# Will this change to a Trainium2 kernel pass its check?

The kernel runs 3 model parts in a row (fastc, vitl, phimoe) on the 8 cores of one Trainium2 chip. It is written with Tile and Bass and kept as a source tree under src/, which a build step joins into one file. The check builds it, runs it in the instruction-level simulator with the race detector on, and compares the outputs with a reference. The source before the change passes.

## The change

~~~diff
--- a/src/common/norms.py
+++ b/src/common/norms.py
@@ -42,44 +42,46 @@
     return list(range(tiles)) if alone else [k for j in range(half) for k in (half + j, j)]
 class Turner:
     def __init__(self, m, done, home, rows, p=None):
-        self.m, self.done, self.home, self.rows, self.p, self.free = m, done, home, rows, p or slice(0, 128), [None, None]
+        self.m, self.done, self.home, self.rows, self.p, self.free = m, done, home, rows, p or slice(0, 128), {}
         self.pitch = self.p.stop - self.p.start
-    def flip(self, src, tiles, xn=None):
+    def flip(self, src, tiles, xn=None, first=6):
         m, half, ticks = self.m, tiles // 2, []
         for i in range(2):
-            m.pe.wait(xn, self.free[i])
+            m.pe.wait(xn, self.free.get(first + i))
             for j in range(half):
-                to = m.arena.bank16(6 + i)[:, j * self.pitch : (j + 1) * self.pitch]
+                to = m.arena.bank16(first + i)[:, j * self.pitch : (j + 1) * self.pitch]
                 t = m.nc.tensor.transpose(to, src(i * half + j), m.const.ident[self.p, self.p])
             ticks.append(m.pe.did(t))
-        self.flipped = ticks
-        return ticks
-    def _bank(self, i, half):
-        return self.m.arena.bank16(6 + i)[:, 0 : half * self.pitch].rearrange("p (k t) -> p k t", t=self.pitch)
-    def plain(self, out, tiles, cols=None):
-        m, half, ticks, cols = self.m, tiles // 2, [], cols or slice(0, self.rows)
+        self.flipped = first, ticks
+        self.done.at(ticks[1], m.arena.pairs[first // 2])
+        return self.flipped
+    def _bank(self, b, half):
+        return self.m.arena.bank16(b)[:, 0 : half * self.pitch].rearrange("p (k t) -> p k t", t=self.pitch)
+    def _read(self, b, tick):
+        self.free[b] = tick
+        self.done.at(tick, self.m.arena.pairs[b // 2], self.home)
+    def plain(self, out, tiles, of=None):
+        m, half, ticks, (first, flipped) = self.m, tiles // 2, [], of or self.flipped
         for i, line in enumerate((m.act, m.dve)):
-            line.wait(self.flipped[i])
-            src, dst = self._bank(i, half)[:, :, cols], out[:, i * half : (i + 1) * half, :]
-            self.free[i] = line.did(m.nc.scalar.copy(out=dst, in_=src) if i == 0 else m.nc.vector.tensor_copy(out=dst, in_=src))
-            ticks += [self.free[i]] * half
-            self.done.at(self.free[i], m.arena.pairs[3], self.home)
+            line.wait(flipped[i])
+            src, dst = self._bank(first + i, half)[:, :, 0 : self.rows], out[:, i * half : (i + 1) * half, :]
+            t = line.did(m.nc.scalar.copy(out=dst, in_=src) if i == 0 else m.nc.vector.tensor_copy(out=dst, in_=src))
+            self._read(first + i, t)
+            ticks += [t] * half
         return ticks
     def scaled(self, out, tiles, gain, bias, func=ACT.Identity, alone=False):
-        m, half, ticks = self.m, tiles // 2, []
+        m, half, ticks, (first, flipped) = self.m, tiles // 2, [], self.flipped
         for i in range(2):
             by_act = i == 0 or alone or func != ACT.Identity
             line = m.act if by_act else m.dve
-            line.wait(self.flipped[i])
+            line.wait(flipped[i])
             for j in range(half):
-                k, src = i * half + j, self._bank(i, half)[:, j, 0 : self.rows]
+                k, src = i * half + j, self._bank(first + i, half)[:, j, 0 : self.rows]
                 if by_act:
                     t = m.nc.scalar.activation(out=out[:, k, :], in_=src, func=func, scale=gain(k), bias=bias(k))
                 else:
                     t = m.nc.vector.tensor_scalar(out[:, k, :], src, gain(k), bias(k), ALU.mult, ALU.add)
                 ticks.append(line.did(t))
-            self.free[i] = ticks[-1]
-            self.done.at(ticks[-1], m.arena.pairs[3], self.home)
-        self.done.at(self.flipped[1], m.arena.pairs[3])
+            self._read(first + i, ticks[-1])
         return ticks
 
--- a/src/common/warm.py
+++ b/src/common/warm.py
@@ -1,10 +1,10 @@
 def idle_matmul(m, out):
     pick = m.const.pick[:, :, :].rearrange("p j c -> p (j c)")
     return m.nc.tensor.matmul(out, lhsT=m.const.ident[:, :], rhs=pick[:, 0:512], start=True, stop=True)
-def stay_warm(m, n, free=None):
+def stay_warm(m, n, free=None, bank=0):
     m.pe.wait(free)
-    keep_warm(m, n - 1)
-    m.pe.did(idle_matmul(m, m.arena.bank(0)))
+    keep_warm(m, n - 1, bank)
+    m.pe.did(idle_matmul(m, m.arena.bank(bank)))
 def keep_warm(m, n, bank=0):
     for _ in range(n):
         idle_matmul(m, m.arena.bank(bank))
--- a/src/fastc/attend.py
+++ b/src/fastc/attend.py
@@ -36,7 +36,7 @@
         m.pe.wait(rest, zero)
         a = Attention(m, 0.125, *items(m, f), f.rinv, m.const.tops)
         a.play(ORDER)
-        stay_warm(m, 8, a.pair_free[0])
+        stay_warm(m, 12, a.pair_free[0])
         m.act.did(nc.scalar.activation(out=f.rinv[:, 3:4], in_=m.const.half[0:ROWS, 0:1], func=m.fn.Silu))
         done.pe = [f.qT, f.kT, f.rest, f.V, m.const.tops, m.const.minus, m.const.ident, m.const.pick, *f.PT, *m.arena.pairs]
         done.act = [f.qT, f.rinv, m.const.half, *f.PT, *m.arena.pairs[2:]]
--- a/src/fastc/conv.py
+++ b/src/fastc/conv.py
@@ -4,21 +4,20 @@
 from src.common.norms import Turner, in_turn
 from src.common.warm import keep_warm, stay_warm
 from src.fastc.config import EPS, GROUPS, HALO, ROWS, TAPS, WINDOW
-def project(m, f, done, key, w, hT, order):
+def project(m, f, done, key, w, hT, order, bank):
     nc, pe, dve, made = m.nc, m.pe, m.dve, []
     for g in range(GROUPS):
-        add_row(m, m.arena.bank(4 + g)[0:ROWS, :], *f.row(key), ROWS)
+        add_row(m, m.arena.bank(bank + g)[0:ROWS, :], *f.row(key), ROWS)
     for g in range(GROUPS):
-        ps, ticks = m.arena.bank(4 + g)[0:ROWS, :], hT(g)
+        ps, ticks = m.arena.bank(bank + g)[0:ROWS, :], hT(g)
         for n, k in enumerate(order):
             pe.wait(ticks[k])
             last = nc.tensor.matmul(ps, lhsT=f.hT[:, g, k, :], rhs=w[:, k, :], start=False, stop=n == 3)
         made.append(pe.did(last))
     def add(g):
         dve.wait(made[g])
-        t = dve.did(nc.vector.tensor_tensor(f.x[:, g, :], m.arena.bank(4 + g)[0:ROWS, :], f.x[:, g, :], ALU.add))
-        if key == "b_pw2":
-            done.at(t, m.arena.pairs[2])
+        t = dve.did(nc.vector.tensor_tensor(f.x[:, g, :], m.arena.bank(bank + g)[0:ROWS, :], f.x[:, g, :], ALU.add))
+        done.at(t, m.arena.pairs[bank // 2])
         return f.x[:, g, :], t
     out = f.norm.norm_both(m, [lambda: add(0), lambda: add(1)], EPS)
     for g in range(GROUPS if key == "b_pw2" else 0):
@@ -55,16 +54,20 @@
         turner = Turner(m, done, f.hT, ROWS)
         for c in (slice(0, HALO), slice(HALO + WINDOW, 224)):
             zero = pool.did(nc.gpsimd.memset(f.u[:, :, c], 0.0))
+        mix_block = lambda g: lambda k: f.mix_got[:, g, 128 * k : 128 * k + 128]
+        mixT = {}
         def turned_mix(g):
-            turner.flip(lambda k: f.mix_got[:, g, 128 * k : 128 * k + 128], 4)
-            return turner.plain(f.hT[:, g, :, :], 4)
-        xn = project(m, f, done, "b_o", f.wo, turned_mix, in_turn(4))
+            if g == 0:
+                of = [turner.flip(mix_block(j), 4, first=first) for j, first in enumerate((6, 0))]
+                mixT.update((j, turner.plain(f.hT[:, j, :, :], 4, of[j])) for j in range(GROUPS))
+            return mixT[g]
+        xn = project(m, f, done, "b_o", f.wo, turned_mix, in_turn(4), 4)
         done.at(pe.now(), f.wo)
-        keep_warm(m, 7)
+        keep_warm(m, 6)
         hT = []
         for g in range(GROUPS):
             turner.flip(xn_block(g), 4, xn[g])
-            keep_warm(m, 3 if g else 6)
+            keep_warm(m, 2 if g else 6)
             hT.append(turner.scaled(f.hT[:, g, :, :], 4, lambda k: f.cols("g_c", k), lambda k: f.cols("b_c", k), alone=g == 0))
         made = gates = gated(m, f, hT)
         done.at(act.now(), f.gate, m.arena.pairs[0])
@@ -79,20 +82,18 @@
                     last = nc.tensor.matmul(ps, lhsT=f.u[:, t, c : c + 128], rhs=f.diag[:, t, j, :], start=j == 0, stop=j == TAPS - 1)
             conved.append((m.arena.bank(4 + g)[0:ROWS, :], pe.did(last)))
         xn = s.norm_both(m, [lambda: conved[0], lambda: conved[1]], EPS)
-        keep_warm(m, 4)
         def turned_dw(g):
             turner.flip(xn_block(g), 4, xn[g])
             keep_warm(m, 2, 3)
             return turner.scaled(f.hT[:, g, :, :], 4, lambda k: f.cols("g_dw", k), lambda k: f.cols("b_dw", k), ACT.Silu)
         done.at(pe.now(), f.u)
         done.at(gates, f.gate, f.u, m.arena.pairs[1])
-        pe.wait(xn[1])
-        project(m, f, done, "b_pw2", f.pw2, turned_dw, range(4))
+        project(m, f, done, "b_pw2", f.pw2, turned_dw, range(4), 0)
         done.at(pe.now(), f.hT)
-        stay_warm(m, 7)
+        stay_warm(m, 4, bank=2)
         done.pe = [f.mix_got, m.const.ident, m.const.pick, f.rows, f.pw1, f.diag, f.pw2, *m.arena.pairs[0:3]]
         done.act = [f.late.cols]
-        done.dve = [f.x, *s.own(), f.late.cols, f.mask]
+        done.dve = [f.x, *s.own(), f.late.cols, f.mask, m.arena.pairs[2]]
         done.pool = [s.rstd, s.mv, m.const.half]
         done.at(zero, f.u)
 
~~~

## Review

The change moves PSUM banks and the warm-up matmuls of the fastc convolution part and rewrites Turner in src/common/norms.py. What does the conv file do as a whole, and which waits and done records surround the changed lines?

~~~text
$ cat -n src/fastc/conv.py | sed -n '1,80p'
1	from src.common.consts import add_row
2	from src.common.engines import Banks, section
3	from src.common.names import ACT, ALU
4	from src.common.norms import Turner, in_turn
5	from src.common.warm import keep_warm, stay_warm
6	from src.fastc.config import EPS, GROUPS, HALO, ROWS, TAPS, WINDOW
7	def project(m, f, done, key, w, hT, order):
8	    nc, pe, dve, made = m.nc, m.pe, m.dve, []
9	    for g in range(GROUPS):
10	        add_row(m, m.arena.bank(4 + g)[0:ROWS, :], *f.row(key), ROWS)
11	    for g in range(GROUPS):
12	        ps, ticks = m.arena.bank(4 + g)[0:ROWS, :], hT(g)
13	        for n, k in enumerate(order):
14	            pe.wait(ticks[k])
15	            last = nc.tensor.matmul(ps, lhsT=f.hT[:, g, k, :], rhs=w[:, k, :], start=False, stop=n == 3)
16	        made.append(pe.did(last))
17	    def add(g):
18	        dve.wait(made[g])
19	        t = dve.did(nc.vector.tensor_tensor(f.x[:, g, :], m.arena.bank(4 + g)[0:ROWS, :], f.x[:, g, :], ALU.add))
20	        if key == "b_pw2":
21	            done.at(t, m.arena.pairs[2])
22	        return f.x[:, g, :], t
23	    out = f.norm.norm_both(m, [lambda: add(0), lambda: add(1)], EPS)
24	    for g in range(GROUPS if key == "b_pw2" else 0):
25	        done.at(out[g], f.norm.xn[g])
26	    return out
27	def gated(m, f, hT):
28	    nc, pe, act, dve = m.nc, m.pe, m.act, m.dve
29	    gates, values, (rows, at) = Banks(m, (0, 1)), Banks(m, (2, 3)), f.row("b_pw1")
30	    for t in range(4):
31	        b = [gates.take(), values.take()]
32	        ps = [m.arena.bank(i)[:, 0:WINDOW] for i in b]
33	        nc.tensor.matmul(ps[1], lhsT=rows[:, t * 128 : t * 128 + 128], rhs=m.const.pick[:, at, 0:WINDOW], start=True, stop=False)
34	        for j, c in ((0, 512 + t * 128), (1, t * 128)):
35	            out = ps[j].rearrange("p (g t) -> p g t", g=GROUPS)
36	            for n, k in enumerate(in_turn(4)):
37	                pe.wait(hT[0][k], hT[1][k])
38	                last = nc.tensor.matmul(out, lhsT=f.pw1[:, k, c : c + 128], rhs=f.hT[:, :, k, :], start=j == 0 and n == 0, stop=n == 3)
39	            ready = pe.did(last)
40	            if j == 0:
41	                act.wait(ready)
42	                gate = act.did(nc.scalar.activation(out=f.gate[:, t, :], in_=ps[0], func=ACT.Tanh, scale=0.5, bias=f.gate_bias(t)))
43	                gates.give(b[0], gate)
44	        dve.wait(ready, gate)
45	        made = dve.did(nc.vector.scalar_tensor_tensor(f.u[:, t, HALO : HALO + WINDOW], f.gate[:, t, :], 1.0, ps[1], ALU.add, ALU.mult))
46	        values.give(b[1], made)
47	    dve.wait(made)
48	    for side, c in ((0, HALO), (1, WINDOW)):
49	        made = dve.did(nc.vector.tensor_scalar(f.u[:, :, c : c + HALO], f.u[:, :, c : c + HALO], f.mask[:, side : side + 1], None, ALU.mult))
50	    return made
51	def conv(m, f):
52	    nc, pe, act, dve, pool, s = m.nc, m.pe, m.act, m.dve, m.pool, f.norm
53	    xn_block = lambda g: lambda k: s.xn[g][:, 128 * k : 128 * k + 128]
54	    with section(m, "conv") as done:
55	        turner = Turner(m, done, f.hT, ROWS)
56	        for c in (slice(0, HALO), slice(HALO + WINDOW, 224)):
57	            zero = pool.did(nc.gpsimd.memset(f.u[:, :, c], 0.0))
58	        def turned_mix(g):
59	            turner.flip(lambda k: f.mix_got[:, g, 128 * k : 128 * k + 128], 4)
60	            return turner.plain(f.hT[:, g, :, :], 4)
61	        xn = project(m, f, done, "b_o", f.wo, turned_mix, in_turn(4))
62	        done.at(pe.now(), f.wo)
63	        keep_warm(m, 7)
64	        hT = []
65	        for g in range(GROUPS):
66	            turner.flip(xn_block(g), 4, xn[g])
67	            keep_warm(m, 3 if g else 6)
68	            hT.append(turner.scaled(f.hT[:, g, :, :], 4, lambda k: f.cols("g_c", k), lambda k: f.cols("b_c", k), alone=g == 0))
69	        made = gates = gated(m, f, hT)
70	        done.at(act.now(), f.gate, m.arena.pairs[0])
71	        keep_warm(m, 2, 5)
72	        pe.wait(made, zero)
73	        conved = []
74	        for g in range(GROUPS):
75	            for t in range(4):
76	                ps = m.arena.bank(4 + g)[:, t * 128 : t * 128 + 128]
77	                for j in range(TAPS):
78	                    c = g * ROWS + j
79	                    last = nc.tensor.matmul(ps, lhsT=f.u[:, t, c : c + 128], rhs=f.diag[:, t, j, :], start=j == 0, stop=j == TAPS - 1)
80	            conved.append((m.arena.bank(4 + g)[0:ROWS, :], pe.did(last)))
~~~

The lines show project using banks 4 and 5 for both projections, gates in banks 0 and 1, values in 2 and 3, and section recording the last accesses. How does conv end, and which engine holds which tiles in its done lists?

~~~text
$ cat -n src/fastc/conv.py | sed -n '80,110p'
80	            conved.append((m.arena.bank(4 + g)[0:ROWS, :], pe.did(last)))
81	        xn = s.norm_both(m, [lambda: conved[0], lambda: conved[1]], EPS)
82	        keep_warm(m, 4)
83	        def turned_dw(g):
84	            turner.flip(xn_block(g), 4, xn[g])
85	            keep_warm(m, 2, 3)
86	            return turner.scaled(f.hT[:, g, :, :], 4, lambda k: f.cols("g_dw", k), lambda k: f.cols("b_dw", k), ACT.Silu)
87	        done.at(pe.now(), f.u)
88	        done.at(gates, f.gate, f.u, m.arena.pairs[1])
89	        pe.wait(xn[1])
90	        project(m, f, done, "b_pw2", f.pw2, turned_dw, range(4))
91	        done.at(pe.now(), f.hT)
92	        stay_warm(m, 7)
93	        done.pe = [f.mix_got, m.const.ident, m.const.pick, f.rows, f.pw1, f.diag, f.pw2, *m.arena.pairs[0:3]]
94	        done.act = [f.late.cols]
95	        done.dve = [f.x, *s.own(), f.late.cols, f.mask]
96	        done.pool = [s.rstd, s.mv, m.const.half]
97	        done.at(zero, f.u)
~~~

Which files and lines in src use Turner, flip, plain, scaled, flipped or free entries of a turner, and which of them still pass an argument that the change removes?

~~~text
$ grep -rnE 'Turner|\.flip\(|\.plain\(|\.scaled\(|flipped|\.free\b|stay_warm|keep_warm|idle_matmul' src
src/vitl/mlp.py:35:            m.pe.wait(self.made.get(k), None if k else self.banks.free.get(b))
src/vitl/project.py:4:from src.common.norms import Turner, in_turn
src/vitl/project.py:5:from src.common.warm import keep_warm
src/vitl/project.py:23:    turner.flip(lambda k: v.mix_got[:, k, :], 8)
src/vitl/project.py:24:    mixT = turner.plain(v.mixT[:, :, :], 8)
src/vitl/project.py:34:        turner = Turner(m, done, v.mixT, 128)
src/vitl/project.py:38:        keep_warm(m, 9)
src/vitl/project.py:40:        turner.flip(lambda k: s.xn[0][:, 128 * k : 128 * k + 128], 8, xn)
src/vitl/project.py:42:        ticks = turner.scaled(v.hT, 8, lambda k: v.cols("g_m", k), lambda k: v.cols("b_m", k))
src/vitl/enter.py:4:from src.common.warm import keep_warm
src/vitl/enter.py:36:        keep_warm(m, 8)
src/common/warm.py:1:def idle_matmul(m, out):
src/common/warm.py:4:def stay_warm(m, n, free=None):
src/common/warm.py:6:    keep_warm(m, n - 1)
src/common/warm.py:7:    m.pe.did(idle_matmul(m, m.arena.bank(0)))
src/common/warm.py:8:def keep_warm(m, n, bank=0):
src/common/warm.py:10:        idle_matmul(m, m.arena.bank(bank))
src/common/engines.py:44:        self.m, self.banks, self.turn, self.free = m, banks, 0, {}
src/common/engines.py:48:        self.m.pe.wait(self.free.get(b))
src/common/engines.py:51:        self.free[b] = tick
src/common/attention.py:3:from src.common.warm import idle_matmul
src/common/attention.py:21:            idle_matmul(self.m, self.m.arena.bank(7))
src/common/norms.py:43:class Turner:
src/common/norms.py:45:        self.m, self.done, self.home, self.rows, self.p, self.free = m, done, home, rows, p or slice(0, 128), [None, None]
src/common/norms.py:50:            m.pe.wait(xn, self.free[i])
src/common/norms.py:55:        self.flipped = ticks
src/common/norms.py:62:            line.wait(self.flipped[i])
src/common/norms.py:64:            self.free[i] = line.did(m.nc.scalar.copy(out=dst, in_=src) if i == 0 else m.nc.vector.tensor_copy(out=dst, in_=src))
src/common/norms.py:65:            ticks += [self.free[i]] * half
src/common/norms.py:66:            self.done.at(self.free[i], m.arena.pairs[3], self.home)
src/common/norms.py:73:            line.wait(self.flipped[i])
src/common/norms.py:81:            self.free[i] = ticks[-1]
src/common/norms.py:83:        self.done.at(self.flipped[1], m.arena.pairs[3])
src/phimoe/prepare.py:3:from src.common.warm import idle_matmul, keep_warm
src/phimoe/prepare.py:41:        keep_warm(m, 4)
src/phimoe/prepare.py:43:        pe.did(idle_matmul(m, m.arena.bank(0)))
src/fastc/start.py:4:from src.common.warm import keep_warm
src/fastc/start.py:61:        keep_warm(m, 6)
src/fastc/start.py:67:        keep_warm(m, 2)
src/fastc/final.py:4:from src.common.warm import keep_warm
(72 lines in all)
~~~

How do section, at, did, wait and Banks in src/common/engines.py turn recorded ticks into what the Tile scheduler sees?

~~~text
$ cat -n src/common/engines.py | sed -n '1,80p'
1	from contextlib import contextmanager
2	class Line:
3	    def __init__(self, sem, engine):
4	        self.engine, self.sem, self.n, self.seen = engine, sem, 0, {}
5	    def did(self, ins):
6	        ins.then_inc(self.sem, 1)
7	        self.n += 1
8	        return self, self.n
9	    def wait(self, *ticks):
10	        for tick in ticks:
11	            if tick is None:
12	                continue
13	            line, n = tick
14	            if self.seen.get(line, 0) < n:
15	                self.engine.wait_ge(line.sem, n)
16	                self.seen[line] = n
17	    def now(self):
18	        return self, self.n
19	class Done:
20	    def __init__(self):
21	        self.pe, self.act, self.dve, self.pool, self.more = [], [], [], [], {}
22	    def at(self, tick, *tensors):
23	        line, n = tick
24	        self.more.setdefault((line.sem, n), []).extend(tensors)
25	@contextmanager
26	def section(m, name):
27	    lines = {"pe": m.pe, "act": m.act, "dve": m.dve, "pool": m.pool}
28	    for line in lines.values():
29	        line.n, line.seen = 0, {}
30	    done, table = Done(), {}
31	    with m.tc.tile_critical(name=name, done=table):
32	        yield done
33	        for key, line in lines.items():
34	            tensors = getattr(done, key)
35	            assert line.n > 0 or not tensors, (name, key)
36	            if line.n:
37	                table.setdefault((line.sem, line.n), []).extend(whole(t) for t in tensors)
38	        for key, tensors in done.more.items():
39	            table.setdefault(key, []).extend(whole(t) for t in tensors)
40	def whole(t):
41	    return t[(slice(None),) * len(t.shape)]
42	class Banks:
43	    def __init__(self, m, banks):
44	        self.m, self.banks, self.turn, self.free = m, banks, 0, {}
45	    def take(self):
46	        b = self.banks[self.turn % len(self.banks)]
47	        self.turn += 1
48	        self.m.pe.wait(self.free.get(b))
49	        return b
50	    def give(self, b, tick):
51	        self.free[b] = tick
~~~

Done collects a table from semaphore count to tensors, and Line.wait skips counts already seen. The Turner in norms.py is used by fastc and vitl. Which engines in norm_both read banks 4 and 5 and write xn, mv and rstd, and what orders a second norm_both after the first?

~~~text
$ cat -n src/common/norms.py | sed -n '1,50p'
1	from src.common.names import ACT, ALU, BF16, F32
2	class Norm:
3	    def __init__(self, m, name, rows, groups, width, first=0):
4	        self.rows, self.groups, self.width, self.p = rows, groups, width, slice(first, first + rows)
5	        self.parts = max(1, width // 512)
6	        at = m.arena.at
7	        self.stats = at(name + "_stats", [128, groups, self.parts, 6], F32)
8	        self.mv = at(name + "_mv", [128, groups, 2], F32)
9	        self.rstd = at(name + "_rstd", [128, groups], F32)
10	        self.xn = [at(f"{name}_xn{g}", [128, width], BF16) for g in range(groups)]
11	    def clear(self, m):
12	        return m.pool.did(m.nc.gpsimd.memset(self.mv[:, :, :], 1.0))
13	    def part(self, m, g, c, x, ready):
14	        m.dve.wait(ready)
15	        self.last = m.dve.did(m.nc.vector.bn_stats(out=self.stats[self.p, g, c, :], in_=x))
16	    def measure(self, m, g, eps):
17	        nc, dve, pool, p = m.nc, m.dve, m.pool, self.p
18	        dve.wait(self.last)
19	        dve.wait(dve.did(nc.vector.bn_aggr(out=self.mv[p, g, :], in_=self.stats[p, g, :, :])))
20	        pool.wait(dve.did(nc.vector.tensor_scalar(self.mv[p, g, 1:2], self.mv[p, g, 1:2], eps, None, ALU.add)))
21	        return pool.did(nc.gpsimd.tensor_tensor(self.rstd[:, g : g + 1], self.mv[:, g, 1:2], m.const.half[:, 0:1], ALU.pow))
22	    def rows_of(self, g):
23	        return self.mv[self.p, g, 0:1], self.rstd[self.p, g : g + 1]
24	    def apply(self, m, g, x, eps, root=None):
25	        m.dve.wait(root or self.measure(m, g, eps))
26	        return m.dve.did(m.nc.vector.tensor_scalar(self.xn[g][self.p, :], x, *self.rows_of(g), ALU.subtract, ALU.mult))
27	    def norm(self, m, g, x, eps, ready):
28	        self.part(m, g, 0, x, ready)
29	        return self.apply(m, g, x, eps)
30	    def norm_both(self, m, made, eps):
31	        x0, t = made[0]()
32	        self.part(m, 0, 0, x0, t)
33	        root = self.measure(m, 0, eps)
34	        x1, t1 = made[1]()
35	        first = self.apply(m, 0, x0, eps, root)
36	        self.part(m, 1, 0, x1, t1)
37	        return [first, self.apply(m, 1, x1, eps)]
38	    def own(self):
39	        return [self.stats, self.mv, self.rstd]
40	def in_turn(tiles, alone=False):
41	    half = tiles // 2
42	    return list(range(tiles)) if alone else [k for j in range(half) for k in (half + j, j)]
43	class Turner:
44	    def __init__(self, m, done, home, rows, p=None):
45	        self.m, self.done, self.home, self.rows, self.p, self.free = m, done, home, rows, p or slice(0, 128), [None, None]
46	        self.pitch = self.p.stop - self.p.start
47	    def flip(self, src, tiles, xn=None):
48	        m, half, ticks = self.m, tiles // 2, []
49	        for i in range(2):
50	            m.pe.wait(xn, self.free[i])
~~~

Both norms run on the DVE queue, with rstd on Pool, per norms.py lines 13 to 37. The earlier list of turner users was cut at forty lines; which remaining places in src/fastc call the turner or the warm-up functions?

~~~text
$ grep -rnE 'Turner|\.flip\(|\.plain\(|\.scaled\(|stay_warm|keep_warm|idle_matmul|project\(' src/fastc
src/fastc/start.py:4:from src.common.warm import keep_warm
src/fastc/start.py:61:        keep_warm(m, 6)
src/fastc/start.py:67:        keep_warm(m, 2)
src/fastc/final.py:4:from src.common.warm import keep_warm
src/fastc/final.py:20:        keep_warm(m, 9 if g else 1)
src/fastc/conv.py:4:from src.common.norms import Turner, in_turn
src/fastc/conv.py:5:from src.common.warm import keep_warm, stay_warm
src/fastc/conv.py:7:def project(m, f, done, key, w, hT, order):
src/fastc/conv.py:55:        turner = Turner(m, done, f.hT, ROWS)
src/fastc/conv.py:59:            turner.flip(lambda k: f.mix_got[:, g, 128 * k : 128 * k + 128], 4)
src/fastc/conv.py:60:            return turner.plain(f.hT[:, g, :, :], 4)
src/fastc/conv.py:61:        xn = project(m, f, done, "b_o", f.wo, turned_mix, in_turn(4))
src/fastc/conv.py:63:        keep_warm(m, 7)
src/fastc/conv.py:66:            turner.flip(xn_block(g), 4, xn[g])
src/fastc/conv.py:67:            keep_warm(m, 3 if g else 6)
src/fastc/conv.py:68:            hT.append(turner.scaled(f.hT[:, g, :, :], 4, lambda k: f.cols("g_c", k), lambda k: f.cols("b_c", k), alone=g == 0))
src/fastc/conv.py:71:        keep_warm(m, 2, 5)
src/fastc/conv.py:82:        keep_warm(m, 4)
src/fastc/conv.py:84:            turner.flip(xn_block(g), 4, xn[g])
src/fastc/conv.py:85:            keep_warm(m, 2, 3)
src/fastc/conv.py:86:            return turner.scaled(f.hT[:, g, :, :], 4, lambda k: f.cols("g_dw", k), lambda k: f.cols("b_dw", k), ACT.Silu)
src/fastc/conv.py:90:        project(m, f, done, "b_pw2", f.pw2, turned_dw, range(4))
src/fastc/conv.py:92:        stay_warm(m, 7)
src/fastc/ffn.py:4:from src.common.norms import Turner, in_turn
src/fastc/ffn.py:5:from src.common.warm import keep_warm
src/fastc/ffn.py:27:        turner, hT = Turner(m, done, f.hT, ROWS), []
src/fastc/ffn.py:29:            turner.flip(lambda k: s.xn[g][:, 128 * k : 128 * k + 128], 4)
src/fastc/ffn.py:31:            keep_warm(m, 3 if g else warm, 3)
src/fastc/ffn.py:32:            hT.append(turner.scaled(f.hT[:, g, :, :], 4, lambda k: f.cols("g_" + tag, k), lambda k: f.cols("b_" + tag, k), alone=g == 0))
src/fastc/attend.py:4:from src.common.warm import keep_warm, stay_warm
src/fastc/attend.py:35:        keep_warm(m, 13)
src/fastc/attend.py:39:        stay_warm(m, 8, a.pair_free[0])
src/fastc/qkv.py:5:from src.common.norms import Turner, in_turn
src/fastc/qkv.py:6:from src.common.warm import keep_warm
src/fastc/qkv.py:14:        turner, raw_in, rot_in, sent = Turner(m, done, f.hT, ROWS), {}, {}, {}
src/fastc/qkv.py:15:        def project(g, i, hT):
src/fastc/qkv.py:39:            turner.flip(lambda k: s.xn[g][:, 128 * k : 128 * k + 128], 4)
src/fastc/qkv.py:40:            keep_warm(m, 0 if g else 5, 3)
src/fastc/qkv.py:41:            hT = turner.scaled(f.hT[:, g, :, :], 4, lambda k: f.cols("g_a", k), lambda k: f.cols("b_a", k), alone=g == 0)
src/fastc/qkv.py:45:            project(g, 0, hT)
(42 lines in all)
~~~

Which banks and tensors does the vitl project section use with the turner, and what do its done lists name for pair 3?

~~~text
$ cat -n src/vitl/project.py | sed -n '1,60p'
1	from src.common.consts import add_row
2	from src.common.engines import section
3	from src.common.names import ALU
4	from src.common.norms import Turner, in_turn
5	from src.common.warm import keep_warm
6	from src.phimoe.config import LAST, ROWS
7	from src.vitl.config import EPS, SLOPE
8	def turn_bias(m, v):
9	    nc, dve, b = m.nc, m.dve, v.cols.at["b_up"]
10	    with section(m, "vl_bias") as done:
11	        both = v.cols.cols[:, b : b + 32].unsqueeze(1).to_broadcast([128, 2, 32])
12	        dve.wait(dve.did(nc.vector.tensor_scalar(v.up2[:, :, :], both, SLOPE, None, ALU.mult)))
13	        pid, twice = m.pid_dve, v.up2[:, :, :].rearrange("p a t -> p (a t)")
14	        for t, u, n in ((0, pid, 4), (4, (pid & 6) + ((pid + 1) & 1), 4), (8, (pid & 6) + 2, 24)):
15	            dve.did(nc.vector.tensor_copy(out=v.b_up[:, t : t + n], in_=twice[:, m.ds(u * 4, n)]))
16	        done.dve = [v.cols.cols, v.up2, v.b_up]
17	def add_mix(m, v, turner):
18	    nc, pe = m.nc, m.pe
19	    halves = [(m.arena.bank(4 + c), slice(512 * c, 512 * c + 512)) for c in range(2)]
20	    for ps, cols in halves:
21	        add_row(m, ps, v.b_o[:, cols], 0, 128)
22	        nc.tensor.matmul(ps, lhsT=m.const.ident[:, :], rhs=v.xr[:, :], start=False, stop=False)
23	    turner.flip(lambda k: v.mix_got[:, k, :], 8)
24	    mixT = turner.plain(v.mixT[:, :, :], 8)
25	    for c, (ps, cols) in enumerate(halves):
26	        for n, k in enumerate(in_turn(8)):
27	            pe.wait(mixT[k])
28	            last = nc.tensor.matmul(ps, lhsT=v.mixT[:, k, :], rhs=v.wo[:, k, cols], start=False, stop=n == 7)
29	        v.norm.part(m, 0, c, ps, pe.did(last))
30	def project(m, v, h):
31	    nc, pe, dve, s = m.nc, m.pe, m.dve, v.norm
32	    x = m.arena.pairs[2][:, :, :].rearrange("p b c -> p (b c)")
33	    with section(m, "vl_project") as done:
34	        turner = Turner(m, done, v.mixT, 128)
35	        add_mix(m, v, turner)
36	        done.at(pe.now(), v.mix_got, v.b_o, v.xr, v.mixT, v.wo, m.arena.pairs[2])
37	        xn = s.apply(m, 0, x, EPS)
38	        keep_warm(m, 9)
39	        turner.home = v.hT
40	        turner.flip(lambda k: s.xn[0][:, 128 * k : 128 * k + 128], 8, xn)
41	        done.at(pe.now(), s.xn[0])
42	        ticks = turner.scaled(v.hT, 8, lambda k: v.cols("g_m", k), lambda k: v.cols("b_m", k))
43	        dve.wait(ticks[3], ticks[7])
44	        sent = dve.did(nc.vector.tensor_copy(out=h.last_send[:, :, :], in_=v.hT[:, :, LAST : LAST + ROWS]))
45	        done.at(sent, h.last_send)
46	        dve.did(nc.vector.tensor_tensor(v.xb[:, :], x, v.b_down[:, :], ALU.add))
47	        done.pe = [m.const.ident, m.const.pick, m.arena.pairs[0]]
48	        done.act = [v.mixT, v.cols.cols]
49	        done.dve = [v.mixT, v.cols.cols, v.xb, v.b_down, *s.own(), *s.xn, m.arena.pairs[2]]
50	        done.pool = [s.rstd, s.mv, m.const.half]
51	def last_to_all(m, h, cc):
52	    cc.from_core(m, 7, h.last_got[:, :, :], h.last_send[:, :, :])
~~~

Outside src/fastc only src/vitl/project.py lines 23 to 42 use the turner, without cols. How does fastc ffn use the turner, the banks and the done lists?

~~~text
$ cat -n src/fastc/ffn.py | sed -n '1,80p'
1	from src.common.consts import add_row
2	from src.common.engines import Banks, section
3	from src.common.names import ACT, ALU
4	from src.common.norms import Turner, in_turn
5	from src.common.warm import keep_warm
6	from src.fastc.config import GROUPS, HIDDEN, ROWS
7	def add_bias(m, out, rows, r, n):
8	    return m.nc.tensor.matmul(out, lhsT=rows[:, :], rhs=m.const.ident[:, r : r + 1].to_broadcast([128, n]), start=False, stop=True)
9	def up_tiles(m, f, up, tag, hT, banks):
10	    nc, pe, act, ticks = m.nc, m.pe, m.act, []
11	    for t in range(16):
12	        b, w, c = banks.take(), up[t * len(up) // 16], t * 128 % (HIDDEN // len(up))
13	        ps = m.arena.bank(b)[:, 0 : GROUPS * ROWS].rearrange("p (g t) -> p g t", g=GROUPS)
14	        for i, k in enumerate(in_turn(4)):
15	            pe.wait(hT[0][k], hT[1][k])
16	            last = nc.tensor.matmul(ps, lhsT=w[:, k, c : c + 128], rhs=f.hT[:, :, k, :], start=i == 0, stop=i == 3)
17	        act.wait(pe.did(last))
18	        ticks.append(act.did(nc.scalar.activation(out=f.hid[:, :, t, :], in_=ps, func=ACT.Silu, bias=f.cols(f"b_{tag}up", t))))
19	        banks.give(b, ticks[t])
20	    return ticks
21	def ffn(m, f, x, tag, up, down, meanwhile, tail, warm, now=(0, 1)):
22	    nc, pe, act, s = m.nc, m.pe, m.act, f.norm
23	    rows, columns = 16 // len(down), f.early if tag == "f1" else f.late
24	    row, at = f.row("b_" + tag + "down")
25	    with section(m, "ffn_" + tag) as done:
26	        meanwhile.before()
27	        turner, hT = Turner(m, done, f.hT, ROWS), []
28	        for g in range(GROUPS):
29	            turner.flip(lambda k: s.xn[g][:, 128 * k : 128 * k + 128], 4)
30	            done.at(pe.now(), s.xn[g])
31	            keep_warm(m, 3 if g else warm, 3)
32	            hT.append(turner.scaled(f.hT[:, g, :, :], 4, lambda k: f.cols("g_" + tag, k), lambda k: f.cols("b_" + tag, k), alone=g == 0))
33	        meanwhile.emit()
34	        hid = up_tiles(m, f, up, tag, hT, Banks(m, (0, 1, 2, 3)))
35	        meanwhile.later(hid[1])
36	        done.at(pe.now(), f.hT, m.arena.pairs[0], m.arena.pairs[1])
37	        done.at(act.now(), m.arena.pairs[0], m.arena.pairs[1])
38	        for g in range(GROUPS):
39	            ps = m.arena.bank(4 + g)[0:ROWS, :]
40	            add_row(m, ps, row, at, ROWS)
41	            for k in range(16):
42	                pe.wait(hid[k])
43	                last = nc.tensor.matmul(ps, lhsT=f.hid[:, g, k, :], rhs=down[k // rows][:, k % rows, :], start=False, stop=k == 15)
44	            made = pe.did(last)
45	            if g in now:
46	                join(m, f, done, x, g, made, tail)
47	            if g == 0:
48	                meanwhile.between()
49	        meanwhile.end()
50	        done.pe += [*up, *down, f.rows, m.const.ident, m.const.pick, f.hid, m.arena.pairs[2]]
51	        done.act += [columns.cols, f.hid]
52	        done.dve += [f.x, *s.own(), columns.cols]
53	        done.pool += [s.rstd, s.mv, m.const.half]
54	        meanwhile.last(done)
55	def join(m, f, done, x, g, made, tail):
56	    m.dve.wait(made)
57	    old, home = (x[g][:, :], x[g]) if isinstance(x, list) else (x[:, g, :], x)
58	    t = m.dve.did(m.nc.vector.scalar_tensor_tensor(f.x[:, g, :], m.arena.bank(4 + g)[0:ROWS, :], 0.5, old, ALU.mult, ALU.add))
59	    done.at(t, m.arena.pairs[2], home)
60	    tail(done, g, t)
61	def then_norm(m, f, eps):
62	    def tail(done, g, tick):
63	        done.at(f.norm.norm(m, g, f.x[:, g, :], eps, tick), f.norm.xn[g])
64	    return tail
~~~

What precedes stay_warm in the fastc attend section, and which engine reads each PSUM pair there last?

~~~text
$ cat -n src/fastc/attend.py | sed -n '1,60p'
1	from src.common.attention import Attention
2	from src.common.engines import section
3	from src.common.exchange import swap
4	from src.common.warm import keep_warm, stay_warm
5	from src.fastc.config import GROUPS, HALO, OWN, ROWS, WINDOW
6	from src.fastc.plan import ORDER, ROW_TILES
7	def items(m, f):
8	    maxes, exps, mixes = [], [], []
9	    for i in range(10):
10	        q = f.qT[:, HALO + 128 * i : HALO + 128 * i + 128]
11	        for c in range(2):
12	            keys = [(0, f.kT[:, 640 * c : 640 * c + 512]), (512, f.kT[:, 640 * c + 512 : 640 * c + 640])]
13	            maxes.append((q, keys, 640, i, f.part[:, i, c : c + 1], f.part[:, i, :] if c else None))
14	    rows = [(ts, f.qT[64:65, HALO + 128 * ts[0] : HALO + 128 * ts[-1] + 128]) for ts in ROW_TILES]
15	    tiles = [f.kT[:, OWN * r : OWN * r + 128] for r in range(8)] + [f.rest[:, j, :] for j in range(2)]
16	    for r in range(8):
17	        PT, q = f.PT[r % 2], f.qT[:, OWN * r : OWN * r + WINDOW]
18	        for first in (0, 3, 6, 9):
19	            ks = range(first, min(first + 3, 10))
20	            n = len(ks) * WINDOW
21	            exps.append((r, [(WINDOW * a, tiles[k], q) for a, k in enumerate(ks)], n, PT[:, WINDOW * first : WINDOW * first + n], r))
22	        for g in range(GROUPS):
23	            at = [WINDOW * k + ROWS * g for k in range(10)]
24	            pieces = [(PT[:, c : c + 128], f.V[:, k, 0:65]) for k, c in enumerate(at)]
25	            mixes.append((r, 65 * g, pieces, (ROWS, f.mix_send[:, r, :, :], GROUPS) if g else None))
26	    return maxes, rows, exps, mixes
27	def attend(m, f):
28	    nc, pool = m.nc, m.pool
29	    with section(m, "fc_attend") as done:
30	        by_core = f.kT[:, :].rearrange("p (r t) -> p r t", t=OWN)
31	        for j in range(2):
32	            rest = pool.did(nc.gpsimd.tensor_copy(out=f.rest[:, j, :].rearrange("p (r t) -> p r t", t=16), in_=by_core[:, :, 128 + 16 * j : 144 + 16 * j]))
33	        for PT in f.PT:
34	            zero = pool.did(nc.gpsimd.memset(PT[:, 10 * WINDOW :], 0.0))
35	        keep_warm(m, 13)
36	        m.pe.wait(rest, zero)
37	        a = Attention(m, 0.125, *items(m, f), f.rinv, m.const.tops)
38	        a.play(ORDER)
39	        stay_warm(m, 8, a.pair_free[0])
40	        m.act.did(nc.scalar.activation(out=f.rinv[:, 3:4], in_=m.const.half[0:ROWS, 0:1], func=m.fn.Silu))
41	        done.pe = [f.qT, f.kT, f.rest, f.V, m.const.tops, m.const.minus, m.const.ident, m.const.pick, *f.PT, *m.arena.pairs]
42	        done.act = [f.qT, f.rinv, m.const.half, *f.PT, *m.arena.pairs[2:]]
43	        done.dve = [f.part, m.const.tops, f.rinv, f.mix_send, m.arena.pairs[0], m.arena.pairs[1], m.arena.pairs[3]]
44	        done.pool = [f.kT, f.rest, *f.PT]
45	def to_owners(f):
46	    return swap(f.mix_got[0:ROWS, :, :].rearrange("p g (r c) -> p g r c", c=64), f.mix_send[:, :, :, :], "R p S g c -> S p g R c")
~~~

In the attend section PE's last work is stay_warm, behind pair_free[0]; one ACT activation follows it. Where does Attention set pair_free, and which accesses to pair 0 does that tick cover?

~~~text
$ cat -n src/common/attention.py | sed -n '1,80p'
1	from src.common.engines import Banks
2	from src.common.names import ACT, ALU, AXIS_X
3	from src.common.warm import idle_matmul
4	class Attention:
5	    def __init__(self, m, scale, maxes, rows, exps, mixes, rinv, tops):
6	        self.m, self.scale, self.rinv, self.tops, self.read = m, scale, rinv, tops, {}
7	        self.left = {"m": iter(maxes), "r": iter(rows), "e": iter(exps), "v": iter(mixes)}
8	        self.pair_free, self.turn, self.top, self.row, self.exp, self.mixed = [None, None], 0, {}, [], {}, {}
9	        self.ring, self.norm = Banks(m, (4, 5, 6)), None
10	    def play(self, order):
11	        emit = {"m": self.max, "r": self.minus, "e": self.weigh, "v": self.mix}
12	        for c in order.replace(" ", ""):
13	            self.warm = c == "M"
14	            emit[c.lower()](*next(self.left[c.lower()]))
15	        assert all(next(rest, None) is None for rest in self.left.values())
16	    def max(self, q, pieces, width, tile, part, parts):
17	        nc, pe, dve, p = self.m.nc, self.m.pe, self.m.dve, self.turn % 2
18	        self.turn += 1
19	        ps = self.m.arena.pairs[p][:, :, :].rearrange("p b c -> p (b c)")
20	        for _ in range(width // 320 * self.warm):
21	            idle_matmul(self.m, self.m.arena.bank(7))
22	        pe.wait(self.pair_free[p])
23	        for c, keys in pieces:
24	            last = nc.tensor.matmul(ps[:, c : c + keys.shape[1]], lhsT=q, rhs=keys, start=True, stop=True)
25	        dve.wait(pe.did(last))
26	        top = self.tops[:, tile % 4, 64:65]
27	        if part is None:
28	            dve.wait(self.read.get(tile - 4))
29	        t = self.pair_free[p] = dve.did(nc.vector.tensor_reduce(out=top if part is None else part, in_=ps[:, 0:width], axis=AXIS_X, op=ALU.max))
30	        if parts is not None:
31	            dve.wait(t, self.read.get(tile - 4))
32	            t = dve.did(nc.vector.tensor_reduce(out=top, in_=parts, axis=AXIS_X, op=ALU.max))
33	        self.top[tile] = t
34	    def minus(self, tiles, out):
35	        nc, pe, act = self.m.nc, self.m.pe, self.m.act
36	        b = self.ring.take()
37	        ps = self.m.arena.bank(b)[:, 0 : 128 * len(tiles)]
38	        for a, tile in enumerate(tiles):
39	            pe.wait(self.top[tile])
40	            last = nc.tensor.matmul(ps[:, 128 * a : 128 * a + 128], lhsT=self.tops[:, tile % 4, :], rhs=self.m.const.minus[:, :], start=True, stop=True)
41	        t = pe.did(last)
42	        self.read.update(dict.fromkeys(tiles, t))
43	        act.wait(t)
44	        self.row.append(act.did(nc.scalar.copy(out=out, in_=ps[64:65, :])))
45	        self.ring.give(b, self.row[-1])
46	    def weigh(self, window, pieces, width, out, row):
47	        nc, pe, act = self.m.nc, self.m.pe, self.m.act
48	        b = self.ring.take()
49	        ps = self.m.arena.bank(b)
50	        pe.wait(self.row[row])
51	        for c, keys, q in pieces:
52	            last = nc.tensor.matmul(ps[:, c : c + q.shape[1]], lhsT=keys, rhs=q, start=True, stop=True)
53	        act.wait(pe.did(last), self.mixed.get(window - 2))
54	        t = act.did(nc.scalar.activation(out=out, in_=ps[:, 0:width], func=ACT.Exp, scale=self.scale))
55	        self.exp[window] = t
56	        self.ring.give(b, t)
57	    def mix(self, window, column, pieces, end):
58	        nc, pe, dve = self.m.nc, self.m.pe, self.m.dve
59	        ps = self.m.arena.bank(7)
60	        pe.wait(self.exp[window], self.norm)
61	        for k, (weights, values) in enumerate(pieces):
62	            last = nc.tensor.matmul(ps[:, column : column + 65], lhsT=weights, rhs=values, start=k == 0, stop=k == len(pieces) - 1)
63	        t = self.mixed[window] = pe.did(last)
64	        if end:
65	            rows, send, groups = end
66	            got = ps[0:rows, 0 : groups * 65].rearrange("p (s c) -> p s c", c=65)
67	            rinv = self.rinv[0:rows, 0:groups].unsqueeze(2)
68	            dve.wait(t)
69	            dve.wait(dve.did(nc.vector.reciprocal(rinv, got[:, :, 64:65])))
70	            self.norm = dve.did(nc.vector.tensor_tensor(out=send, in0=got[:, :, 0:64], in1=rinv.to_broadcast([rows, groups, 64]), op=ALU.mult))
~~~

In src/common/consts.py, what does add_row write and read, and with which start flag by default?

~~~text
$ cat -n src/common/consts.py | sed -n '15,40p'
15	                                         pattern=[[-1, 128]], channel_multiplier=1))
16	        done.at(first, self.ident)
17	        done.at(pool.did(g.memset(self.half[:, :], -0.5)), self.half)
18	        pool.wait(pool.did(g.memset(self.pick[:, :, :], 0.0)))
19	        done.at(pool.did(g.affine_select(out=self.pick[:, :, :], in_=self.pick[:, :, :], compare_op=ALU.not_equal, fill=1.0, base=0,
20	                                         pattern=[[-32, 4], [0, WIDE]], channel_multiplier=1)), self.pick)
21	        pool.wait(first)
22	        done.at(pool.did(g.tensor_scalar(self.minus[:, :], self.ident[:, :], -1.0, None, ALU.mult)), self.minus, self.ident)
23	    def make_rest(self, m, done):
24	        done.at(m.pool.did(m.nc.gpsimd.memset(self.tops[:, :, :], 0.0)), self.tops)
25	def add_row(m, out, rows, j, n, first=True, last=False):
26	    return m.nc.tensor.matmul(out, lhsT=m.const.pick[:, j, 0:n], rhs=rows, start=first, stop=last)
~~~

consts.py lines 25 to 26 show add_row opening the bank with start set.

## Verdict

1. The change turns both mix groups first, group 1 through banks 0 and 1; moves b_pw2 from banks 4 and 5 to 0 and 1; drops pe.wait(xn[1]) (conv.py 89); puts the closing warm-up in bank 2.
2. Mix copies against the later keep_warm and gates in banks 0 and 1: ACT and DVE ticks return in mixT[1]; project waits for ticks[k] for each k (line 14) before that warm-up. Closed.
3. b_pw2 add_row overwriting gates: DVE waits for each gate (44), PE waits for made (72). Closed.
4. The dropped wait guarded banks 4 and 5 while norm_both read them. They are not rewritten in conv now; flip still waits for xn[g], and done.dve gains pairs[2] at the last DVE count. Norm scratch: group 0 is rewritten behind made[0], hence behind xn[0]; group 1 behind made[1], hence behind xn[1] (norms.py 30-37).
5. f.hT rewrites: ACT and DVE wait for flips that follow the old matmuls on PE. Closed.
6. Closing warm-up in bank 2: DVE's value reads precede made. Closed. In attend it keeps pair_free[0].
7. Done: _read lists the flipped pair with hT, flip lists PE's use, add lists pair 0 for b_pw2. Closed for ffn f2.
8. vitl/project.py passes no cols and sets home before flip; the free dictionary keeps keys 6 and 7. Closed.
9. The weightiest risk is step 4; it is ordered.

Forecast: passes.

## The check

~~~text
tile_stack_fastc_vitl_phimoe.py: 39 modules, 1882 lines
Relative error of output 0 in the simulator: 3.694e-03
Relative error of output 1 in the simulator: 4.543e-03
Relative error of output 2 in the simulator: 5.692e-03
1 passed
~~~

## What the pass rests on

The changed kernel passed, with relative errors up to 5.692e-03. The change removed pe.wait(xn[1]) ahead of the second project, so the wait for xn[g] inside turned_dw carries the order alone. Does the race detector report PE reading xn without that wait?

In turned_dw the argument xn[g] makes PE wait, inside Turner.flip, for the DVE instruction that writes s.xn[g]. The old pe.wait(xn[1]) covered both groups before project; it is gone, and the tick of the convolution that PE holds precedes the norm. Without xn[g] the remaining waits in flip are for the last copies out of banks 6 and 7: for group 0 those of the norm_c turn, for group 1 those of group 0 in turned_dw. PE has already waited for both, and neither covers the write of the xn to be turned. PE can then transpose xn0 and xn1 while DVE still writes them, a data race.

~~~diff
--- a/src/fastc/conv.py
+++ b/src/fastc/conv.py
@@ -83,7 +83,7 @@
             conved.append((m.arena.bank(4 + g)[0:ROWS, :], pe.did(last)))
         xn = s.norm_both(m, [lambda: conved[0], lambda: conved[1]], EPS)
         def turned_dw(g):
-            turner.flip(xn_block(g), 4, xn[g])
+            turner.flip(xn_block(g), 4)
             keep_warm(m, 2, 3)
             return turner.scaled(f.hT[:, g, :, :], 4, lambda k: f.cols("g_dw", k), lambda k: f.cols("b_dw", k), ACT.Silu)
         done.at(pe.now(), f.u)
~~~

Data race: the build succeeds and the simulator stops with RaceCondition on fc_n_xn0, between the DVE tensor_scalar write in Norm.apply and the PE transpose read in Turner.flip, in the conv section.

~~~text
tile_stack_fastc_vitl_phimoe.py: 39 modules, 1882 lines
E   concourse.bass_interp.WorkerRaceCondition: Worker process crashed during simulation: 1 (exit code 1), 2 (exit code 1), 3 (exit code 1), 4 (exit code 1), 5 (exit code 1), 6 (exit code 1), 7 (exit code 1), 8 (exit code 1)
E   Worker 1 raised bass_rust.RaceCondition: Single-core race (core 0)
E   READ(timed_kernel/fc_n_xn0_116) without proper synchronization with prior op WRITE(timed_kernel/fc_n_xn0_116) which is DVE instruction #157, but this READ is only synchronized with DVE instructions through #153.
E   Prior Instruction I-1790 : DVE TensorScalarPtr wait:S[did_pool]>=24 out=[dt.bfloat16@timed_kernel/fc_n_xn0_116_set:[[512, 84], [1, 512]]] in=[dt.float32@banks45_set:[[1024, 84], [1, 512]], dt.float32@timed_kernel/fc_n_mv_114_set:[[4, 84], [1, 1]], dt.float32@timed_kernel/fc_n_rstd_115_set:[[2, 84], [1, 1]]] op0=AluOpType.subtract reverse0=False op1=AluOpType.mult reverse1=False apply_transpose=False is_tensor_scalar_addr=False is_scalar_tensor_tensor=False is_tensor_tensor_scan=False negate_second_output=False  update:S[did_dve]++1 layer=timed_kernel
E   Current Instruction I-1803 :  PE Matmult out=[dt.bfloat16@banks67_set:[[2048, 128], [1, 128]]] in=[dt.bfloat16@timed_kernel/ident_94_set:[[128, 128], [1, 128]], dt.bfloat16@timed_kernel/fc_n_xn0_116_set:[[512, 128], [1, 128]]] start_tensor_calc=True stop_tensor_calc=True is_transpose=True tile_size=(128, 128) tile_position=(0, 0)  layer=timed_kernel
E   Prior WRITE AP: PhysicalAccessPattern(ap=[[512, 84], [1, 512]], offset=0, dtype=dt.bfloat16, dynamic_ap_info=None, memref='timed_kernel/fc_n_xn0_116', memsetref='timed_kernel/fc_n_xn0_116_set', shape_register=None, bass_ap=None)
E   Current READ AP: PhysicalAccessPattern(ap=[[512, 128], [1, 128]], offset=0, dtype=dt.bfloat16, dynamic_ap_info=None, memref='timed_kernel/fc_n_xn0_116', memsetref='timed_kernel/fc_n_xn0_116_set', shape_register=None, bass_ap=None)
E   Shadow view of prior WRITE:53
E   Shadow view of current READ:54
E   Prior Instruction Traceback:
E     File "test_sim_stack_fastc_vitl_phimoe.py", line 1161, in test_tile_stack_fastc_vitl_phimoe
E       _rtest()
E     File "test_sim_stack_fastc_vitl_phimoe.py", line 867, in test_tile_stack_fastc_vitl_phimoe
E       _ret = tile_stack_fastc_vitl_phimoe_kernel(tc, ins, outs)
E     File "src/main.py:12, in tile_stack_fastc_vitl_phimoe_kernel
E       schedule__run(common_machine__Machine(tc, ins, outs))
E     File "src/schedule.py:102, in schedule__run
E       schedule__fastc(m, f, v, h, stream)
E     File "src/schedule.py:41, in schedule__fastc
E       fastc_conv__conv(m, f)
E     File "src/fastc/conv.py:84, in fastc_conv__conv
E       xn = s.norm_both(m, [lambda: conved[0], lambda: conved[1]], fastc_config__EPS)
E     File "src/common/norms.py:35, in norm_both
E       first = self.apply(m, 0, x0, eps, root)
E     File "src/common/norms.py:26, in apply
E       return m.dve.did(m.nc.vector.tensor_scalar(self.xn[g][self.p, :], x, *self.rows_of(g), common_names__ALU.subtract, common_names__ALU.mult))
E   Current Instruction Traceback:
E     File "test_sim_stack_fastc_vitl_phimoe.py", line 1161, in test_tile_stack_fastc_vitl_phimoe
E       _rtest()
E     File "test_sim_stack_fastc_vitl_phimoe.py", line 867, in test_tile_stack_fastc_vitl_phimoe
E       _ret = tile_stack_fastc_vitl_phimoe_kernel(tc, ins, outs)
E     File "src/main.py:12, in tile_stack_fastc_vitl_phimoe_kernel
E       schedule__run(common_machine__Machine(tc, ins, outs))
E     File "src/schedule.py:102, in schedule__run
E       schedule__fastc(m, f, v, h, stream)
E     File "src/schedule.py:41, in schedule__fastc
E       fastc_conv__conv(m, f)
E     File "src/fastc/conv.py:91, in fastc_conv__conv
E       fastc_conv__project(m, f, done, "b_pw2", f.pw2, turned_dw, range(4), 0)
E     File "src/fastc/conv.py:12, in fastc_conv__project
...
E     File "src/common/norms.py:53, in flip
E       t = m.nc.tensor.transpose(to, src(i * half + j), m.const.ident[self.p, self.p])
E   caused by RuntimeError: in instruction I-1803: OpDebugInfo(OpDebugInfoData { op_name: None, tensorizer_id: None, filename: Some("tile_stack_fastc_vitl_phimoe.py"), lineno: Some(426), bass_funcname: Some("common_norms__Turner.flip"), kernel_name: Some("test_tile_stack_fastc_vitl_phimoe:timed_kernel"), 
E   (The other workers' errors are in this exception's `raised`, and on stderr.)
1 failed
~~~

## Why

In src/fastc/conv.py the change drops pe.wait(xn[1]) and moves the b_pw2 sums from banks 4 and 5 to banks 0 and 1, so their add_row no longer overwrites the banks that norm_both reads on DVE. What remains for fc_n_xn0 and fc_n_xn1 is the argument xn[g] in turned_dw, on which Turner.flip makes PE wait. With it the kernel passed. Without it the run stopped with RaceCondition: the PE transpose read fc_n_xn0, synchronized with DVE through #153, while the write was DVE #157. The bank move, the mix copies through banks 0 and 1 and the done entries were not tested separately. In these runs the kernel held where each transpose of a normalized block in conv came after a PE wait for its DVE write, and raced where turned_dw had none.

Read before the verdict: src/fastc/conv.py:1-80, src/fastc/conv.py:80-110, src/common/engines.py:1-80, src/common/norms.py:1-50, src/vitl/project.py:1-60, src/fastc/ffn.py:1-80, src/fastc/attend.py:1-60, src/common/attention.py:1-80, src/common/consts.py:15-40.
